# Will this change to a Trainium2 kernel pass its check?

The kernel runs 3 model parts in a row (pe, gru, lumina) on the 8 cores of one Trainium2 chip. It is written with Tile and Bass and kept as a source tree under src/, which a build step joins into one file. The check builds it, runs it in the instruction-level simulator with the race detector on, and compares the outputs with a reference. The source before the change passes.

## The change

~~~diff
--- a/src/common/rope.py
+++ b/src/common/rope.py
@@ -21,19 +21,22 @@
         k.act.after(k.pe, self.turned)
         for i, (angles, out) in enumerate(jobs):
             cols = ps[:, 4 * i * P : (4 * i + angles.shape[1]) * P]
-            self.copied = k.act.mark(nc.scalar.copy(out, cols.rearrange("p (t c b) -> p t c b", c=8, b=16)))
+            self.copied = k.act.mark(nc.scalar.copy(out, cols.rearrange("p (t n) -> p t n", n=P)))
+def by_tile(table, tiles, first, count):
+    return table[:, :].rearrange("p (n t) -> p t n", t=tiles)[:, first : first + count]
 class Turn:
     turned = sin = done = None
 def rotate(k, raw, raw_mark, n, cos, sin, bank, bank_free, t1, t2, outs):
     nc, sb, r = k.nc, k.sb, Turn()
     ps = sb.bank(bank)[:, 0:n]
+    seen = lambda ap: ap.rearrange("p (c i b) -> p c i b", c=8, b=16)
     k.pe.after(*raw_mark)
     k.pe.after(*bank_free)
     r.turned = k.pe.mark(nc.tensor.matmul(ps, lhsT=sb.k_turn[:, :], rhs=raw, start=True, stop=True))
     k.dve.after(*raw_mark)
-    nc.vector.tensor_mul(t1, raw, cos)
+    nc.vector.tensor_mul(seen(t1), seen(raw), cos)
     k.dve.after(k.pe, r.turned)
-    r.sin = k.dve.chain(nc.vector.tensor_mul(t2, ps, sin))
+    r.sin = k.dve.chain(nc.vector.tensor_mul(seen(t2), seen(ps), sin))
     for rows, dst in outs:
         inst = nc.vector.tensor_tensor(out=dst, in0=t1[rows], in1=t2[rows], op=ALU.add)
     r.done = k.dve.mark(inst)
--- a/src/lumina/enter.py
+++ b/src/lumina/enter.py
@@ -44,7 +44,7 @@
         k.pe.after(line, mark)
     batch.done(k.pool)
     angles = rope.Tables(sb.l_angx, BANK_ANGLES)
-    angles.add(k, [(sb.l_angn[:, i], out[:, :].rearrange("p (c s b) -> p s c b", s=2, b=16)) for i, out in enumerate((sb.l_cosT, sb.l_sinT))])
+    angles.add(k, [(sb.l_angn[:, i], rope.by_tile(out, 2, 0, 2)) for i, out in enumerate((sb.l_cosT, sb.l_sinT))])
     return angles.copied
 def blank(k):
     nc, sb = k.nc, k.sb
--- a/src/lumina/layer.py
+++ b/src/lumina/layer.py
@@ -6,6 +6,7 @@
     for key, out, in_ in load.projection_weights(k):
         k.stream.push(key, out, in_, [(k.pe, k.up_done[7])])
 def prefetch_late(k):
+    k.x.arrived(k.sp, "nall")
     for key, out, in_ in load.mlp_weights(k):
         k.stream.push(key, out, in_, [(k.pe, k.down_done)])
 class Beside:
--- a/src/lumina/load.py
+++ b/src/lumina/load.py
@@ -19,5 +19,5 @@
     )]
 def angles(k, batch):
     for i, name in enumerate(("lumina_cos", "lumina_sin")):
-        batch.load(k.nc.gpsimd, k.sb.l_angn[:, i], k.ins[name][:, :].rearrange("(t p) d -> p t d", p=128))
+        batch.load(k.nc.gpsimd, k.sb.l_angn[:, i], k.ins[name][:, :].rearrange("(p t) d -> p t d", t=2))
 
--- a/src/lumina/plan.py
+++ b/src/lumina/plan.py
@@ -60,7 +60,7 @@
 HEADS_USE = (
     "k_mats", "k_eps", "k_minus", "v_cols", "pe_y0", "g_w_o", "g_hC", "g_b_o", "g_y1", "l_mod", "l_g1", "l_g2", "l_nall", "l_hT", "l_cosT", "l_sinT",
     "l_sq", "l_rs", "l_ln", "l_qg", "l_t1", "l_t2", "l_qa", "l_ka", "l_va", "l_PT", "l_lnr", "l_rl", "l_m2", "l_mix", "l_send", "l_recv", "l_w_qkv",
-    "l_w_o",
+    "l_w_o", "l_w_gate", "l_w_up", "l_w_down",
 )
 TAIL_USE = (
     "k_mats", "k_eps", "l_mod", "l_g2", "l_recv", "l_x2", "l_xT", "l_x2b", "l_c", "l_sq2", "l_rstd", "l_h2", "l_h2all", "l_w_gate", "l_w_up",
--- a/src/lumina/project.py
+++ b/src/lumina/project.py
@@ -44,6 +44,7 @@
 def run(k, h, tables, ones):
     sb = k.sb
     raws, squares, turns = {}, {}, {}
+    angles = [t[:, :].rearrange("p (s c b) -> p c s b", s=2, b=16) for t in (sb.l_cosT, sb.l_sinT)]
     plan = packs(sb)
     k.pe.after(k.act, tables)
     raws[0], squares[0] = product(k, 0, h)
@@ -58,6 +59,6 @@
         if i == 1:
             v = values(k, 1, h)
         k.dve.after(k.act, tables)
-        turns[i] = rope.rotate(k, sb.l_qg[:, i], (k.dve, normed[i]), TOKENS, sb.l_cosT[:, :], sb.l_sinT[:, :], i, (k.dve, normed[i]), sb.l_t1[:, i], sb.l_t2[:, i], plan[i][1])
+        turns[i] = rope.rotate(k, sb.l_qg[:, i], (k.dve, normed[i]), TOKENS, angles[0], angles[1], i, (k.dve, normed[i]), sb.l_t1[:, i], sb.l_t2[:, i], plan[i][1])
     return turns, v
 
--- a/src/pe/config.py
+++ b/src/pe/config.py
@@ -8,7 +8,7 @@
 EPS = 1e-5
 SCALE = 0.125
 CHUNKS = ((0, 4, 0, 512, 64, 0), (4, 4, 512, 512, 64, 64), (8, 2, 1024, 256, 32, 128))
-def columns(ap, chunk):
-    _, blocks, at, n, _, _ = chunk
-    return ap[:, at : at + n].rearrange("p (c i b) -> p i c b", c=CORES, i=blocks)
+def angles_of(table, chunk):
+    first, blocks = chunk[0], chunk[1]
+    return table[:, P * first : P * (first + blocks)].rearrange("p (i c b) -> p c i b", c=CORES, b=SLOTS)
 
--- a/src/pe/first.py
+++ b/src/pe/first.py
@@ -1,9 +1,8 @@
 from src.common import rope, tables
 from src.pe import norm, project
-from src.pe.config import CHUNKS, TILES, columns
+from src.pe.config import CHUNKS, TILES
 LAST = {3: 0, 7: 1, 9: 2}
 ROTATE = {8: 0, 10: 1, 12: 2}
-ANGLES = {5: 0, 7: 1, 8: 2}
 IDLE = {1: 3, 2: 3, 3: 3, 7: 2, 9: 2}
 def blank(k):
     nc, sb = k.nc, k.sb
@@ -13,10 +12,13 @@
 def run(k, loads):
     sb = k.sb
     n, p = norm.Norm(), project.Chunks()
-    p.blank = blank(k)
     tables.use(k, tables.GATES)
     loads.consts.done(k.pe)
+    loads.angles.done(k.pool)
     angles = rope.Tables(sb.pe_angx, project.BANK_SPARE)
+    for t0, count in ((0, 4), (4, 4), (8, 2)):
+        angles.add(k, [(sb.pe_angn[:, a, t0 : t0 + count], rope.by_tile(out, TILES, t0, count)) for a, out in enumerate((sb.pe_cosT, sb.pe_sinT))])
+    k.pe.after(k.act, angles.copied)
     norm.stats(k, n, 0, loads.x[0])
     norm.rows(k, n, 0)
     norm.stats(k, n, 1, loads.x[1])
@@ -34,11 +36,8 @@
             norm.turn(k, n, t - 1, (0, 1), project.BANK_SPARE, IDLE.get(t - 1, 0))
         if t == 3:
             scaled, bias = project.fold(k, loads.qkv, loads.early)
-        i = ANGLES.get(t)
-        if i is not None:
-            loads.angles.done(k.pool)
-            c = CHUNKS[i]
-            angles.add(k, [(sb.pe_angn[:, a, c[0] : c[0] + c[1]], columns(out, c)) for a, out in enumerate((sb.pe_cosT, sb.pe_sinT))])
+        if t == 9:
+            p.blank = blank(k)
         i = ROTATE.get(t)
         if i is not None:
             project.turn(k, p, i, CHUNKS[i], angles.copied)
--- a/src/pe/layer.py
+++ b/src/pe/layer.py
@@ -17,9 +17,9 @@
     loads = Loads(k)
     load.x_tiles(k, loads.x)
     consts.load(k, loads.consts)
+    load.angles(k, loads.angles)
     load.projection_weights(k, loads.qkv)
     vectors.load_early(k, loads.early)
-    load.angles(k, loads.angles)
     vectors.load_late(k, loads.late)
     return loads
 def run(k):
--- a/src/pe/load.py
+++ b/src/pe/load.py
@@ -6,7 +6,7 @@
         batches[t].load(k.nc.sync, k.sb.pe_x[:, t], k.ins["pe_x"][t * 128 : (t + 1) * 128, :])
 def angles(k, batch):
     for i, name in enumerate(("pe_cos", "pe_sin")):
-        batch.load(k.nc.scalar, k.sb.pe_angn[:, i], k.ins[name][:, :].rearrange("(t p) d -> p t d", p=128))
+        batch.load(k.nc.scalar, k.sb.pe_angn[:, i], k.ins[name][:, :].rearrange("(p t) d -> p t d", t=TILES))
 def own_rows(k, batch):
     nc, sb = k.nc, k.sb
     x = k.ins["pe_x"][:, :].rearrange("(i c b) d -> c i b d", c=8, b=16)
--- a/src/pe/project.py
+++ b/src/pe/project.py
@@ -1,6 +1,6 @@
 from src.common import rope
 from src.common.names import ACT, ALU, P
-from src.pe.config import CHUNKS, KC
+from src.pe.config import CHUNKS, KC, angles_of
 BANK_Q, BANK_K, BANKS_TURN, BANK_V, BANK_SPARE = 2, 3, (4, 5), 6, 7
 def fold(k, weights, early):
     nc, sb = k.nc, k.sb
@@ -66,7 +66,7 @@
         outs = [(slice(0, 64), dst[0:64, 0, cols]), (slice(64, 128), dst[0:64, 1, cols])]
         before = s.turns.get((i - 1, which))
         s.turns[i, which] = rope.rotate(
-            k, sb.pe_qb[:, which, 0:n], (k.act, s.raw[i, which]), n, sb.pe_cosT[:, cols], sb.pe_sinT[:, cols], BANKS_TURN[which],
+            k, sb.pe_qb[:, which, 0:n], (k.act, s.raw[i, which]), n, angles_of(sb.pe_cosT, chunk), angles_of(sb.pe_sinT, chunk), BANKS_TURN[which],
             (k.dve, before.sin if before else None), sb.pe_t1[:, which, 0:n], sb.pe_t2[:, which, 0:n], outs,
         )
 def values(k, s, i, chunk, mark, bias):
--- a/src/schedule.py
+++ b/src/schedule.py
@@ -10,7 +10,6 @@
     y0, y1, y2 = Rows(k, "y0", 160, 1024), Rows(k, "y1", 96, 768), Rows(k, "y2", 32, 1536)
     with trunk(k, "trunk"):
         y, entry = pe.run(k)
-        lumina.prefetch_late(k)
         beside = lumina.Beside(k)
         def rows_of_y0():
             wide, narrow = mlp.rows(k, y)
@@ -23,6 +22,7 @@
         y0.arrived(k, k.sp)
     y0.store(k, k.outs[0], 10, 0)
     with passage(k, "heads", plan.HEADS_USE, (y1.buf,)):
+        lumina.prefetch_late(k)
         lumina.heads(k, early, beside.angles, x, y1)
         y1.arrived(k, k.sp)
     y1.store(k, k.outs[1], 6, 0)
~~~

## Review

Nothing has been printed yet beyond the change itself. This first listing asks which files stand under src, so that the places where memory, streams and semaphores are set can be opened next.

~~~text
$ wc -l src/*
    1 src/NAME
  206 src/build.py
   34 src/common/arena.py
   30 src/common/consts.py
   26 src/common/exchange.py
   29 src/common/lines.py
    7 src/common/names.py
   43 src/common/norm.py
   19 src/common/results.py
   40 src/common/rope.py
   13 src/common/sections.py
   49 src/common/softmax.py
   23 src/common/stream.py
    6 src/common/tables.py
   57 src/common/vectors.py
    4 src/common/warm.py
    5 src/gru/config.py
   30 src/gru/layer.py
   18 src/gru/load.py
   21 src/gru/output.py
   23 src/gru/plan.py
   27 src/gru/state.py
   98 src/gru/steps.py
   44 src/lumina/attention.py
   10 src/lumina/config.py
   64 src/lumina/enter.py
   31 src/lumina/layer.py
   22 src/lumina/load.py
   51 src/lumina/mlp.py
   39 src/lumina/mod.py
   45 src/lumina/output.py
   68 src/lumina/plan.py
   62 src/lumina/project.py
   19 src/lumina/reduce.py
   35 src/main.py
   84 src/pe/attention.py
   13 src/pe/config.py
   51 src/pe/first.py
   63 src/pe/layer.py
   32 src/pe/load.py
   61 src/pe/mlp.py
   42 src/pe/norm.py
   49 src/pe/output.py
   45 src/pe/plan.py
   82 src/pe/project.py
   34 src/schedule.py
 1855 total
~~~

The listing showed src/schedule.py with 34 lines among the files. This call asks in what order the trunk and heads sections open, and which lines stand around the moved prefetch_late call.

~~~text
$ cat -n src/schedule.py | sed -n '1,34p'
1	from src.common.results import Rows
2	from src.common.sections import passage, trunk
3	from src.gru import layer as gru
4	from src.lumina import enter, plan
5	from src.lumina import layer as lumina
6	from src.pe import layer as pe
7	from src.pe import mlp
8	def run(k):
9	    sb = k.sb
10	    y0, y1, y2 = Rows(k, "y0", 160, 1024), Rows(k, "y1", 96, 768), Rows(k, "y2", 32, 1536)
11	    with trunk(k, "trunk"):
12	        y, entry = pe.run(k)
13	        lumina.prefetch_late(k)
14	        beside = lumina.Beside(k)
15	        def rows_of_y0():
16	            wide, narrow = mlp.rows(k, y)
17	            y0.send(k, 0, 128, sb.pe_y0n[:, 0], (k.act, wide))
18	            y0.send(k, 128, 32, sb.pe_y0n[0:32, 1], (k.dve, narrow))
19	            return (k.act, wide), (k.dve, narrow)
20	        g, late, early = gru.run(k, entry, beside.calls(rows_of_y0))
21	        x = enter.norm_and_send(k, g, late, y0.pieces[-1])
22	        y1.send(k, 64, 32, sb.g_y1[0:32, 1], (k.act, late))
23	        y0.arrived(k, k.sp)
24	    y0.store(k, k.outs[0], 10, 0)
25	    with passage(k, "heads", plan.HEADS_USE, (y1.buf,)):
26	        lumina.heads(k, early, beside.angles, x, y1)
27	        y1.arrived(k, k.sp)
28	    y1.store(k, k.outs[1], 6, 0)
29	    with passage(k, "tail", plan.TAIL_USE, (y2.buf,)):
30	        rows = lumina.tail(k, x)
31	        y2.send(k, 0, 32, sb.l_yn[:, :], (k.act, rows))
32	        k.x.departed(k.pool, k.x.sent)
33	        y2.arrived(k, k.sp)
34	    y2.store(k, k.outs[2], 2, 0)
~~~

The listing showed src/common/stream.py with 23 lines. This call asks which engine issues a pushed load, which semaphore it increments and what a push waits for.

~~~text
$ cat -n src/common/stream.py | sed -n '1,23p'
1	LANES = 6
2	class Stream:
3	    def __init__(self, tc, sp):
4	        self.sp = sp
5	        self.sems = [tc.alloc_semaphore(f"stream_{i}") for i in range(LANES)]
6	        self.count = 0
7	        self.at = {}
8	    def push(self, key, out, in_, free=()):
9	        i, lane = self.count, self.count % LANES
10	        if i >= LANES:
11	            self.sp.e.wait_ge(self.sems[lane], 16 * (i // LANES))
12	        for line, mark in free:
13	            self.sp.after(line, mark)
14	        self.sp.e.dma_start(out=out, in_=in_).then_inc(self.sems[lane], 16)
15	        self.at[key] = i
16	        self.count += 1
17	    def wait(self, line, key):
18	        i = self.at[key]
19	        lane, value = i % LANES, 16 * (i // LANES + 1)
20	        name = f"stream_{lane}"
21	        if line.seen.get(name, 0) < value:
22	            line.e.wait_ge(self.sems[lane], value)
23	            line.seen[name] = value
~~~

The listing showed src/common/sections.py with 13 lines. This call asks what trunk and passage do with the use lists, such as the HEADS_USE tuple that the change lengthens.

~~~text
$ cat -n src/common/sections.py | sed -n '1,13p'
1	from contextlib import contextmanager
2	def trunk(k, name):
3	    return k.tc.tile_critical(name=name)
4	@contextmanager
5	def passage(k, name, uses, buffers=()):
6	    fin = k.tc.alloc_semaphore(f"fin_{name}")
7	    lines = (k.pe, k.act, k.dve, k.pool, k.sp)
8	    done = {(fin, len(lines)): [*k.sb.whole(uses), *(b[:, :, :] for b in buffers)]}
9	    with k.tc.tile_critical(name=name, done=done):
10	        yield
11	        for line in lines:
12	            line.after(line, line.n)
13	            line.e.nop().then_inc(fin, 1)
~~~

The listing showed src/common/rope.py with 40 lines, which the change edits. This call asks how Tables lays out its bank, its staging tile and its waits.

~~~text
$ cat -n src/common/rope.py | sed -n '1,40p'
1	from src.common.names import ALU, P
2	class Tables:
3	    def __init__(self, wide, bank):
4	        self.wide, self.bank, self.turned, self.copied = wide, bank, 0, 0
5	    def add(self, k, jobs):
6	        nc, sb = k.nc, k.sb
7	        k.pool.after(k.pe, self.turned)
8	        for i, (angles, _) in enumerate(jobs):
9	            n = angles.shape[1]
10	            for h in range(2):
11	                src = angles.unsqueeze(3).broadcast_to([P, n, 32, 2])
12	                spread = k.pool.mark(nc.gpsimd.tensor_copy(self.wide[:, 4 * i : 4 * i + n, h], src))
13	        k.pe.after(k.pool, spread)
14	        k.pe.after(k.act, self.copied)
15	        ps = sb.bank_bf(self.bank)
16	        for i, (angles, _) in enumerate(jobs):
17	            for t in range(angles.shape[1]):
18	                src = self.wide[:, 4 * i + t].rearrange("p h i two -> p (h i two)")
19	                inst = nc.tensor.transpose(ps[:, (4 * i + t) * P : (4 * i + t + 1) * P], src, sb.k_ident[:, :])
20	        self.turned = k.pe.mark(inst)
21	        k.act.after(k.pe, self.turned)
22	        for i, (angles, out) in enumerate(jobs):
23	            cols = ps[:, 4 * i * P : (4 * i + angles.shape[1]) * P]
24	            self.copied = k.act.mark(nc.scalar.copy(out, cols.rearrange("p (t c b) -> p t c b", c=8, b=16)))
25	class Turn:
26	    turned = sin = done = None
27	def rotate(k, raw, raw_mark, n, cos, sin, bank, bank_free, t1, t2, outs):
28	    nc, sb, r = k.nc, k.sb, Turn()
29	    ps = sb.bank(bank)[:, 0:n]
30	    k.pe.after(*raw_mark)
31	    k.pe.after(*bank_free)
32	    r.turned = k.pe.mark(nc.tensor.matmul(ps, lhsT=sb.k_turn[:, :], rhs=raw, start=True, stop=True))
33	    k.dve.after(*raw_mark)
34	    nc.vector.tensor_mul(t1, raw, cos)
35	    k.dve.after(k.pe, r.turned)
36	    r.sin = k.dve.chain(nc.vector.tensor_mul(t2, ps, sin))
37	    for rows, dst in outs:
38	        inst = nc.vector.tensor_tensor(out=dst, in0=t1[rows], in1=t2[rows], op=ALU.add)
39	    r.done = k.dve.mark(inst)
40	    return r
~~~

passage marks fin per line. Hazards named: blank moved after the first rotation, PSUM bank 7 sharing, stream lane counts, table layout. What does blank write in src/pe/first.py?

~~~text
$ cat -n src/pe/first.py | sed -n '1,51p'
1	from src.common import rope, tables
2	from src.pe import norm, project
3	from src.pe.config import CHUNKS, TILES, columns
4	LAST = {3: 0, 7: 1, 9: 2}
5	ROTATE = {8: 0, 10: 1, 12: 2}
6	ANGLES = {5: 0, 7: 1, 8: 2}
7	IDLE = {1: 3, 2: 3, 3: 3, 7: 2, 9: 2}
8	def blank(k):
9	    nc, sb = k.nc, k.sb
10	    k.pool.chain(nc.gpsimd.memset(sb.pe_va[:, :, 64:192], 1.0))
11	    k.pool.chain(nc.gpsimd.memset(sb.pe_qa[64:128, :, :], 0.0))
12	    return k.pool.chain(nc.gpsimd.memset(sb.pe_ka[64:128, :, :], 1.0))
13	def run(k, loads):
14	    sb = k.sb
15	    n, p = norm.Norm(), project.Chunks()
16	    p.blank = blank(k)
17	    tables.use(k, tables.GATES)
18	    loads.consts.done(k.pe)
19	    angles = rope.Tables(sb.pe_angx, project.BANK_SPARE)
20	    norm.stats(k, n, 0, loads.x[0])
21	    norm.rows(k, n, 0)
22	    norm.stats(k, n, 1, loads.x[1])
23	    norm.rows(k, n, 1)
24	    norm.scale(k, n, 0)
25	    norm.turn(k, n, 0, (0, 1), project.BANK_SPARE, 10)
26	    marks = {}
27	    for t in range(2, TILES + 3):
28	        if t < TILES:
29	            norm.stats(k, n, t, loads.x[t])
30	            norm.rows(k, n, t)
31	        if t - 1 < TILES:
32	            norm.scale(k, n, t - 1)
33	            k.pe.after(k.act, angles.copied)
34	            norm.turn(k, n, t - 1, (0, 1), project.BANK_SPARE, IDLE.get(t - 1, 0))
35	        if t == 3:
36	            scaled, bias = project.fold(k, loads.qkv, loads.early)
37	        i = ANGLES.get(t)
38	        if i is not None:
39	            loads.angles.done(k.pool)
40	            c = CHUNKS[i]
41	            angles.add(k, [(sb.pe_angn[:, a, c[0] : c[0] + c[1]], columns(out, c)) for a, out in enumerate((sb.pe_cosT, sb.pe_sinT))])
42	        i = ROTATE.get(t)
43	        if i is not None:
44	            project.turn(k, p, i, CHUNKS[i], angles.copied)
45	            project.values(k, p, i, CHUNKS[i], marks[i][2], bias)
46	        i = LAST.get(t - 1)
47	        if i is not None:
48	            marks[i] = project.products(k, p, i, CHUNKS[i], [(k.act, n.copied[t - 1]), (k.dve, scaled)])
49	            project.raw(k, p, i, CHUNKS[i][3], marks[i])
50	    k.norms, p.last, p.angles = n, marks[2][2], angles.copied
51	    return p
~~~

Open hazards remain blank order, bank 7 and the rotated tile bytes. Which tile does src/pe/project.py write in turn, and where do BANK_SPARE and the raw copies stand?

~~~text
$ cat -n src/pe/project.py | sed -n '1,80p'
1	from src.common import rope
2	from src.common.names import ACT, ALU, P
3	from src.pe.config import CHUNKS, KC
4	BANK_Q, BANK_K, BANKS_TURN, BANK_V, BANK_SPARE = 2, 3, (4, 5), 6, 7
5	def fold(k, weights, early):
6	    nc, sb = k.nc, k.sb
7	    weights.done(k.pe)
8	    early.done(k.pe)
9	    ps, pv = sb.bank(BANK_Q), sb.bank(BANK_K)[:, 0:P]
10	    for i in range(2):
11	        for c in range(KC):
12	            nc.tensor.matmul(ps[:, i : i + 1], lhsT=sb.w_qkv[:, i, c], rhs=sb.v_ba[:, c : c + 1], start=(c == 0), stop=False)
13	        inst = nc.tensor.matmul(ps[:, i : i + 1], lhsT=sb.v_bqkv[:, i], rhs=sb.k_ones[0:1, 0:1], start=False, stop=True)
14	    qk = k.pe.mark(inst)
15	    for c in range(KC):
16	        nc.tensor.matmul(pv, lhsT=sb.v_ba[:, c : c + 1].broadcast_to([P, P]), rhs=sb.w_qkv[:, 2, c], start=(c == 0), stop=False)
17	    v = k.pe.mark(nc.tensor.matmul(pv, lhsT=sb.k_ones[0:1, :], rhs=sb.v_bqkv[:, 2], start=False, stop=True))
18	    early.done(k.dve)
19	    gains = k.dve.mark(nc.vector.tensor_copy(sb.v_gaf[:, :], sb.v_ga[:, :]))
20	    k.dve.after(k.pe, qk)
21	    nc.vector.tensor_copy(sb.v_cqk[:, :], ps[:, 0:2])
22	    k.act.after(k.pe, v)
23	    bias = k.act.mark(nc.scalar.copy(sb.pe_cvb[:, :], pv))
24	    k.dve.after(k.pe, v)
25	    k.dve.after(k.dve, gains)
26	    for c in range(KC):
27	        inst = nc.vector.tensor_scalar_mul(sb.w_qkv[:, :, c], sb.w_qkv[:, :, c], sb.v_gaf[:, c : c + 1])
28	    return k.dve.mark(inst), bias
29	class Chunks:
30	    def __init__(self):
31	        self.raw, self.turns, self.values = {}, {}, {}
32	def products(k, s, i, chunk, ready):
33	    nc, sb = k.nc, k.sb
34	    _, _, t0, n, _, _ = chunk
35	    for line, mark in ready:
36	        k.pe.after(line, mark)
37	    marks = []
38	    for which, bank in enumerate((BANK_Q, BANK_K)):
39	        ps = sb.bank(bank)[:, 0:n]
40	        k.pe.after(k.act, s.raw.get((i - 1, which)))
41	        for c in range(KC):
42	            inst = nc.tensor.matmul(ps, lhsT=sb.w_qkv[:, which, c], rhs=sb.pe_hT[:, c, t0 : t0 + n], start=(c == 0), stop=(c == KC - 1))
43	        marks.append(k.pe.mark(inst))
44	    ps = sb.bank(BANK_V)[:, 0:n]
45	    k.pe.after(k.dve, s.values.get(i - 1))
46	    for t in range(n // P):
47	        for c in range(KC):
48	            at = t0 + t * P
49	            inst = nc.tensor.matmul(ps[:, t * P : (t + 1) * P], lhsT=sb.pe_hT[:, c, at : at + P], rhs=sb.w_qkv[:, 2, c], start=(c == 0), stop=(c == KC - 1))
50	    marks.append(k.pe.mark(inst))
51	    return marks
52	def raw(k, s, i, n, marks):
53	    for which, bank in enumerate((BANK_Q, BANK_K)):
54	        k.act.after(k.pe, marks[which])
55	        before = s.turns.get((i - 1, which))
56	        k.act.after(k.dve, before.sin if before else None)
57	        s.raw[i, which] = k.act.mark(
58	            k.nc.scalar.activation(out=k.sb.pe_qb[:, which, 0:n], in_=k.sb.bank(bank)[:, 0:n], func=ACT.Identity, bias=k.sb.v_cqk[:, which : which + 1], scale=1.0)
59	        )
60	def turn(k, s, i, chunk, tables):
61	    sb = k.sb
62	    _, _, t0, n, _, _ = chunk
63	    cols = slice(t0, t0 + n)
64	    k.dve.after(k.act, tables)
65	    for which, dst in enumerate((sb.pe_qa, sb.pe_ka)):
66	        outs = [(slice(0, 64), dst[0:64, 0, cols]), (slice(64, 128), dst[0:64, 1, cols])]
67	        before = s.turns.get((i - 1, which))
68	        s.turns[i, which] = rope.rotate(
69	            k, sb.pe_qb[:, which, 0:n], (k.act, s.raw[i, which]), n, sb.pe_cosT[:, cols], sb.pe_sinT[:, cols], BANKS_TURN[which],
70	            (k.dve, before.sin if before else None), sb.pe_t1[:, which, 0:n], sb.pe_t2[:, which, 0:n], outs,
71	        )
72	def values(k, s, i, chunk, mark, bias):
73	    nc, sb = k.nc, k.sb
74	    _, _, t0, n, _, _ = chunk
75	    ps = sb.bank(BANK_V)[:, 0:n].rearrange("p (t f) -> p t f", f=P)
76	    a, tiles = t0 // P, n // P
77	    k.dve.after(k.pe, mark)
78	    k.dve.after(k.act, bias)
79	    for h, at in ((0, 0), (1, 192)):
80	        add = sb.pe_cvb[:, 64 * h : 64 * h + 64].unsqueeze(1).broadcast_to([P, tiles, 64])
~~~

src/common/stream.py numbers lanes by push order, and prefetch_late moves to a later place. Which lines over the whole of src push to, or wait on, the stream, and which read the blank marks?

~~~text
$ grep -rnE 'stream\.|\.blank|blank\(|prefetch_|down_done|up_done' src
src/main.py:19:        self.up_done = {}
src/pe/first.py:8:def blank(k):
src/pe/first.py:16:    p.blank = blank(k)
src/pe/output.py:30:        k.stream.wait(k.pe, f"w_o{i}")
src/pe/layer.py:30:        k.stream.push(key, out, in_)
src/pe/layer.py:35:        k.stream.push(key, out, in_, [(k.dve, k.norms.rows[TILES - 1])])
src/pe/layer.py:37:        k.stream.push(key, out, in_, [(k.pe, projected.last)])
src/pe/layer.py:45:        k.stream.push(key, out, in_, [(k.dve, x_mark)])
src/pe/layer.py:61:    lumina_layer.prefetch_early(k)
src/pe/mlp.py:16:            k.stream.wait(k.pe, f"w_up{j // 4}")
src/pe/mlp.py:24:            k.up_done[j // 4] = k.pe.n
src/pe/mlp.py:39:                    k.stream.wait(k.pe, f"w_dn{j // 4}")
src/pe/mlp.py:48:    k.down_done = k.pe.n
src/pe/attention.py:64:    k.pe.after(k.pool, p.blank)
src/gru/output.py:11:        k.stream.wait(k.pe, f"g_w_o{i}")
src/gru/layer.py:6:    up = k.up_done
src/gru/layer.py:9:            k.stream.push(key, out, in_, [(k.pe, mark)])
src/gru/steps.py:77:        k.stream.wait(k.pe, f"g_w_in{i}")
src/gru/steps.py:83:        k.stream.wait(k.pe, f"g_w_back{i}")
src/schedule.py:13:        lumina.prefetch_late(k)
src/lumina/output.py:13:        k.stream.wait(k.pe, f"l_w_o{i}")
src/lumina/layer.py:5:def prefetch_early(k):
src/lumina/layer.py:7:        k.stream.push(key, out, in_, [(k.pe, k.up_done[7])])
src/lumina/layer.py:8:def prefetch_late(k):
src/lumina/layer.py:10:        k.stream.push(key, out, in_, [(k.pe, k.down_done)])
src/lumina/layer.py:23:    ones = enter.blank(k)
src/lumina/mlp.py:10:        k.stream.wait(k.pe, key)
src/lumina/mlp.py:29:    k.stream.wait(k.pe, "l_down")
src/lumina/project.py:17:        k.stream.wait(k.pe, key)
src/lumina/project.py:36:    k.stream.wait(k.pe, "l_qkv4")
src/lumina/mod.py:21:    k.stream.wait(k.pe, key)
src/lumina/enter.py:38:    k.pool.after(k.pe, k.down_done)
src/lumina/enter.py:49:def blank(k):
~~~

schedule.py and the grep put prefetch_late last among pushes in both orders; blank and turn use disjoint partitions or columns. The change adds a wait for nall on sp and rewrites the lumina table copies. In src/lumina/enter.py, who sends nall, and which waits precede the table copies?

~~~text
$ cat -n src/lumina/enter.py | sed -n '1,64p'
1	from src.common import consts, norm, rope
2	from src.common.lines import Batch
3	from src.common.names import ALU, P
4	from src.lumina import load, mod
5	from src.lumina.config import EPS, KC, SHIFT_A, XC
6	BANK_X, BANK_N, BANK_ANGLES = 5, 6, 7
7	def turn(k, rows, mark, bank, out, copier):
8	    ps = k.sb.bank_bf(bank)[:, 0 : XC * 32]
9	    k.pe.after(*mark)
10	    for c in range(XC):
11	        inst = k.nc.tensor.transpose(ps[:, c * 32 : (c + 1) * 32], rows[:, c * P : (c + 1) * P], k.sb.k_ident[0:32, 0:32])
12	    copier.after(k.pe, k.pe.mark(inst))
13	    copy = k.nc.scalar.copy if copier is k.act else k.nc.vector.tensor_copy
14	    return copier.mark(copy(out.rearrange("p c t -> p (c t)"), ps))
15	def norm_and_send(k, g, rows_mark, behind):
16	    nc, sb = k.nc, k.sb
17	    y = sb.g_y1[0:32, 1]
18	    k.dve.after(k.act, rows_mark)
19	    for i in range(2):
20	        inst = nc.vector.bn_stats(sb.v_st[0:32, 0, i], y[:, 384 * i : 384 * i + 384])
21	    k.dve.chain(inst)
22	    stats = k.dve.mark(nc.vector.bn_aggr(sb.v_mv[0:32, 0], sb.v_st[0:32, 0].rearrange("p a b -> p (a b)")))
23	    rs = sb.v_rs[0:32, 0:1]
24	    k.pool.after(k.dve, stats)
25	    k.pool.chain(nc.gpsimd.tensor_scalar_add(rs, sb.v_mv[0:32, 0, 1:2], EPS))
26	    root = k.pool.mark(consts.inverse_root(k, rs, 1, 32))
27	    k.dve.after(k.pool, root)
28	    k.dve.after(k.dve, stats)
29	    n = k.dve.mark(nc.vector.tensor_scalar(out=sb.l_n[0:32, :], in0=y, scalar1=sb.v_mv[0:32, 0, 0:1], scalar2=rs, op0=ALU.subtract, op1=ALU.mult))
30	    k.pe.after(k.act, g.heads[6])
31	    k.pe.after(k.dve, g.tails[6])
32	    x = turn(k, y, (k.act, rows_mark), BANK_X, sb.l_xT[:, :, :], k.act)
33	    k.pool.after(k.dve, turn(k, sb.l_n[0:32, :], (k.dve, n), BANK_N, sb.l_nT[:, :, :], k.dve))
34	    k.x.gather("nall", sb.l_nall[:, :, :, :].rearrange("p r c t -> p r (c t)"), sb.l_nT[:, :, :].rearrange("p c t -> p (c t)"), (k.pool, behind))
35	    return x
36	def load_angles(k):
37	    batch = Batch(k.tc, "l_angles")
38	    k.pool.after(k.pe, k.down_done)
39	    load.angles(k, batch)
40	    return batch
41	def tables(k, batch, free):
42	    sb = k.sb
43	    for line, mark in free:
44	        k.pe.after(line, mark)
45	    batch.done(k.pool)
46	    angles = rope.Tables(sb.l_angx, BANK_ANGLES)
47	    angles.add(k, [(sb.l_angn[:, i], out[:, :].rearrange("p (c s b) -> p s c b", s=2, b=16)) for i, out in enumerate((sb.l_cosT, sb.l_sinT))])
48	    return angles.copied
49	def blank(k):
50	    nc, sb = k.nc, k.sb
51	    nc.vector.memset(sb.l_qa[64:128, :, :], 0.0)
52	    nc.vector.memset(sb.l_ka[64:128, :, :], 1.0)
53	    return k.dve.mark(nc.vector.memset(sb.l_va[:, :, :, :], 1.0))
54	def spread(k, gains):
55	    sb, marks = k.sb, []
56	    k.act.after(k.dve, gains)
57	    k.dve.after(k.dve, gains)
58	    for line in (k.dve, k.act):
59	        k.x.arrived(line, "nall")
60	    for c in range(KC):
61	        dst = sb.l_hT[:, c].rearrange("p (r t) -> p r t", t=32)
62	        line = (k.dve, k.act)[c % 2]
63	        marks.append((line, norm.affine(k, line, dst, sb.l_nall[:, :, c % XC], sb.l_g1[:, c : c + 1], mod.vector(k, SHIFT_A, c))))
64	    return marks
~~~

src/pe/attention.py line 64 holds the wait on p.blank. Does any matmul in this file read pe_qa, pe_ka or pe_va before that wait, now that the memsets are issued near the end of the loop?

~~~text
$ cat -n src/pe/attention.py | sed -n '1,80p'
1	from src.common import softmax, tables
2	from src.common.names import AXIS, P
3	from src.pe.config import CHUNKS, SCALE, TILES
4	PIECES = ((0, 640), (640, 640))
5	BANKS_MAX, BANKS_SCORE, BANKS_OUT = (0, 2), (4, 5), (6, 7)
6	JOBS = [(j, h) for j in range(len(CHUNKS)) for h in range(2)]
7	LEAD = 3
8	LATER = (1, 3)
9	class State:
10	    def __init__(self):
11	        self.max_ring, self.score_ring = softmax.Pass(BANKS_MAX), softmax.Pass(BANKS_SCORE)
12	        self.rows, self.scored, self.weighed, self.inverse, self.divided = {}, {}, {}, {}, {}
13	def max_units(k, s, job):
14	    sb, nc = k.sb, k.nc
15	    j, h = job
16	    _, _, t0, n, _, _ = CHUNKS[j]
17	    tiles = n // P
18	    def unit(t, i):
19	        k0, width = PIECES[i]
20	        softmax.max_unit(k, s.max_ring, sb.pe_qa[:, h, t0 + t * P : t0 + (t + 1) * P], sb.pe_ka[:, h], k0, width, sb.pe_m2[:, h, t, i : i + 1])
21	    def finish():
22	        m = sb.pe_m1[:, h, 0:tiles]
23	        k.dve.after(*s.max_ring.read[s.max_ring.count - 1])
24	        mark = k.dve.mark(nc.vector.reduce_max(out=m, in_=sb.pe_m2[:, h, 0:tiles], axis=AXIS.X))
25	        s.rows[job] = softmax.max_rows(k, m, mark, tiles, s.max_ring, sb.pe_qa[64:65, h, t0 : t0 + n])
26	    return [lambda t=t, i=i: unit(t, i) for t in range(tiles) for i in range(2)] + [finish]
27	def score(k, s, job, t):
28	    sb, (j, h) = k.sb, job
29	    _, _, t0, n, _, _ = CHUNKS[j]
30	    probs = (sb.pe_PT0, sb.pe_PT1)[h]
31	    if t == 0:
32	        k.pe.after(k.act, s.rows[job])
33	    free = (k.pe, s.weighed.get((j - 1, h, t)))
34	    s.scored[job, t] = softmax.score_unit(k, s.score_ring, sb.pe_qa[:, h, t0 : t0 + n], sb.pe_ka[:, h, t * P : (t + 1) * P], n, SCALE, probs[:, t, 0:n], free)
35	def value(k, s, job, t):
36	    sb, (j, h) = k.sb, job
37	    n = CHUNKS[j][3]
38	    probs = (sb.pe_PT0, sb.pe_PT1)[h]
39	    if t == 0:
40	        k.pe.after(k.dve, s.divided.get((j - 1, h)))
41	    s.weighed[j, h, t] = softmax.value_unit(k, sb.bank(BANKS_OUT[h])[:, 0:n], sb.pe_va[:, t, h * P : h * P + P], probs[:, t, 0:n], s.scored[job, t], t == 0, t == TILES - 1)
42	def invert(k, s, job):
43	    sb, (j, h) = k.sb, job
44	    n = CHUNKS[j][3]
45	    mine, sums = softmax.halves(h == 1)
46	    k.act.after(k.pe, s.weighed[j, h, TILES - 1])
47	    k.act.after(k.dve, s.divided.get((j - 1, h)))
48	    k.act.chain(softmax.log(k, sb.pe_ln[mine, 0:n], sb.bank(BANKS_OUT[h])[sums, 0:n]))
49	    s.inverse[job] = k.act.mark(softmax.inverse(k, sb.pe_rl[mine, 0:n], sb.pe_ln[mine, 0:n]))
50	def divide(k, s, job):
51	    sb, (j, h) = k.sb, job
52	    _, _, _, n, each, own = CHUNKS[j]
53	    mine = softmax.halves(h == 1)[0]
54	    src = sb.bank(BANKS_OUT[h])[mine, 0:n].rearrange("p (c w) -> p c w", w=each)
55	    rec = sb.pe_rl[mine, 0:n].rearrange("p (c w) -> p c w", w=each)
56	    k.dve.after(k.act, s.inverse[job])
57	    s.divided[job] = k.dve.mark(k.nc.vector.tensor_mul(sb.pe_mix[mine, :, own : own + each], src, rec))
58	    if h == 1:
59	        k.pool.after(k.dve, s.divided[job])
60	        k.x.scatter(f"mix{j}", sb.pe_mixall[:, :, own : own + each], sb.pe_mix[:, :, own : own + each])
61	def run(k, p):
62	    s = State()
63	    k.pe.after(k.dve, p.values[len(CHUNKS) - 1])
64	    k.pe.after(k.pool, p.blank)
65	    tables.use(k, tables.ATTENTION)
66	    maxes = [call for job in JOBS for call in max_units(k, s, job)]
67	    units = [(job, t) for job in JOBS for t in range(TILES)]
68	    later = {}
69	    for _ in range(9 + LEAD):
70	        maxes.pop(0)()
71	    for i in range(len(units) + 2 + LATER[-1]):
72	        if i < len(units):
73	            score(k, s, *units[i])
74	        if maxes:
75	            maxes.pop(0)()
76	        if 2 <= i < len(units) + 2:
77	            job, t = units[i - 2]
78	            value(k, s, job, t)
79	            if t == TILES - 1:
80	                later[i + LATER[0]] = lambda job=job: invert(k, s, job)
~~~

The attention file waits on p.blank at line 64 before its first read. Bank 7 and the pool engine now carry table work before the norm loop. In src/pe/norm.py, which engines do stats, rows, scale and turn use, and which waits guard bank 7 and pe_hn?

~~~text
$ cat -n src/pe/norm.py | sed -n '1,42p'
1	from src.common import consts
2	from src.common.warm import warm
3	from src.common.names import ALU, P
4	from src.pe.config import CHUNKS, EPS, KC
5	class Norm:
6	    def __init__(self):
7	        self.stats, self.roots, self.rows, self.turned, self.copied = {}, {}, {}, {}, {}
8	def stats(k, s, t, x_batch):
9	    nc, sb, slot = k.nc, k.sb, t % 3
10	    x = sb.pe_x[:, t]
11	    x_batch.done(k.dve)
12	    nc.vector.bn_stats(sb.v_st[:, slot, 0], x[:, 0:512])
13	    m = k.dve.mark(nc.vector.bn_stats(sb.v_st[:, slot, 1], x[:, 512:1024]))
14	    k.dve.after(k.dve, m)
15	    s.stats[t] = k.dve.mark(nc.vector.bn_aggr(sb.v_mv[:, slot], sb.v_st[:, slot].rearrange("p a b -> p (a b)")))
16	def rows(k, s, t):
17	    nc, sb, slot = k.nc, k.sb, t % 3
18	    rs = sb.v_rs[:, slot : slot + 1]
19	    k.pool.after(k.dve, s.stats[t])
20	    k.pool.chain(nc.gpsimd.tensor_scalar_add(rs, sb.v_mv[:, slot, 1:2], EPS))
21	    s.roots[t] = k.pool.mark(consts.inverse_root(k, rs, 1))
22	def scale(k, s, t):
23	    nc, sb, slot = k.nc, k.sb, t % 3
24	    k.dve.after(k.pool, s.roots[t])
25	    k.dve.after(k.dve, s.stats[t])
26	    k.dve.after(k.pe, s.turned.get(t - 4))
27	    s.rows[t] = k.dve.mark(
28	        nc.vector.tensor_scalar(out=sb.pe_hn[:, t % 4], in0=sb.pe_x[:, t], scalar1=sb.v_mv[:, slot, 0:1], scalar2=sb.v_rs[:, slot : slot + 1], op0=ALU.subtract, op1=ALU.mult)
29	    )
30	def turn(k, s, t, banks, spare, idle):
31	    nc, sb, bank = k.nc, k.sb, banks[t % 2]
32	    ps = sb.bank_bf(bank).rearrange("p (k t) -> p k t", k=KC)
33	    warm(k, spare, idle)
34	    k.pe.after(k.dve, s.rows[t])
35	    k.pe.after(k.act, s.copied.get(t - 2))
36	    for c in range(KC):
37	        inst = nc.tensor.transpose(ps[:, c], sb.pe_hn[:, t % 4, c:1024:KC], sb.k_ident[:, :])
38	    s.turned[t] = k.pe.mark(inst)
39	    first, blocks, at, n, _, _ = CHUNKS[min(t // 4, 2)]
40	    dst = sb.pe_hT[:, :, at : at + n].rearrange("p k (c i b) -> p k i c b", c=8, i=blocks)[:, :, t - first]
41	    k.act.after(k.pe, s.turned[t])
42	    s.copied[t] = k.act.mark(nc.scalar.copy(dst, ps.rearrange("p k (c b) -> p k c b", b=16)))
~~~

The weights pushed by prefetch_late now start after nall arrives. In src/lumina/mlp.py, which waits guard the reads of l_w_gate, l_w_up and l_w_down in the tail, and on which engine?

~~~text
$ cat -n src/lumina/mlp.py | sed -n '1,51p'
1	from src.common.names import ACT, P
2	from src.lumina import mod, reduce
3	from src.lumina.config import GATE_M, HC, KC, OWN, TOKENS
4	BANKS_GATE, BANKS_UP, BANKS_DOWN, BANK_SUM, BANK_ROWS = (0, 2), (1, 6), (3, 4, 5, 7), 0, 1
5	def hidden(k):
6	    nc, sb = k.nc, k.sb
7	    silu, hid = {}, {}
8	    k.x.arrived(k.pe, "h2")
9	    for key in ("l_gate", "l_up"):
10	        k.stream.wait(k.pe, key)
11	    for j in range(HC):
12	        gate, up = sb.bank(BANKS_GATE[j % 2])[:, 0:TOKENS], sb.bank(BANKS_UP[j % 2])[:, 0:TOKENS]
13	        k.pe.after(k.act, silu.get(j - 2))
14	        for c in range(KC):
15	            inst = nc.tensor.matmul(gate, lhsT=sb.l_w_gate[:, c, j * P : (j + 1) * P], rhs=sb.l_h2all[:, :, c], start=(c == 0), stop=(c == KC - 1))
16	        k.act.after(k.pe, k.pe.mark(inst))
17	        k.act.after(k.dve, hid.get(j - 2))
18	        silu[j] = k.act.mark(nc.scalar.activation(out=sb.l_sg[:, j % 2], in_=gate, func=ACT.Silu))
19	        k.pe.after(k.dve, hid.get(j - 2))
20	        for c in range(KC):
21	            inst = nc.tensor.matmul(up, lhsT=sb.l_w_up[:, c, j * P : (j + 1) * P], rhs=sb.l_h2all[:, :, c], start=(c == 0), stop=(c == KC - 1))
22	        k.dve.after(k.pe, k.pe.mark(inst))
23	        k.dve.after(k.act, silu[j])
24	        hid[j] = k.dve.mark(nc.vector.tensor_mul(sb.l_hid[:, j], sb.l_sg[:, j % 2], up))
25	    return hid
26	def run(k, x2_mark, sent):
27	    nc, sb = k.nc, k.sb
28	    hid = hidden(k)
29	    k.stream.wait(k.pe, "l_down")
30	    spreads = []
31	    for m in range(KC):
32	        ps = sb.bank(BANKS_DOWN[m % 4])[:, 0:TOKENS]
33	        if m >= 4:
34	            k.pe.after(*spreads[m - 4])
35	        for j in range(HC):
36	            k.pe.after(k.dve, hid[j])
37	            inst = nc.tensor.matmul(ps, lhsT=sb.l_w_down[:, j, m * P : (m + 1) * P], rhs=sb.l_hid[:, j], start=(j == 0), stop=(j == HC - 1))
38	        spreads.append(reduce.spread(k, m, ps, k.pe.mark(inst), sent))
39	    reduce.exchange(k, "ff", spreads, "h2")
40	    ff, mark = reduce.total(k, "ff", BANK_SUM, [])
41	    gate = mod.vector(k, GATE_M, 0, KC).unsqueeze(2).broadcast_to([P, KC, OWN])
42	    k.dve.after(k.pe, mark)
43	    k.dve.chain(nc.vector.tensor_mul(sb.l_c2[:, :, :], ff, gate))
44	    k.dve.after(k.dve, x2_mark)
45	    y = k.dve.mark(nc.vector.tensor_add(sb.l_y[:, :, :], sb.l_c2[:, :, :], sb.l_x2[:, :, :]))
46	    ps = sb.bank_bf(BANK_ROWS, 2)[0:32]
47	    k.pe.after(k.dve, y)
48	    for c in range(KC):
49	        inst = nc.tensor.transpose(ps[:, c * P : (c + 1) * P], sb.l_y[:, c], sb.k_ident[:, :])
50	    k.act.after(k.pe, k.pe.mark(inst))
51	    return k.act.mark(nc.scalar.copy(sb.l_yn[:, :], ps[:, 0 : KC * P]))
~~~

src/lumina/mlp.py lines 9, 10 and 29 wait on the stream for the loads. Still unread, among others, are src/pe/project.py lines 81 and 82, src/common/consts.py and the race detector. Does the changed kernel pass?

## Verdict

1. The change loads positions as p*tiles+t, stores tables in natural order, builds pe tables before the loop, moves blank to t=9 and the MLP prefetch into heads.
2. Layout: by_tile puts row n*tiles+t in that column. Both rotations read (c i b), matching pe norm.turn line 40 and the old lumina (c s b).
3. The pe tables need three adds. All precede the loop; project.turn waits for the last copy. Bank 7 and pe_angx stay guarded by rope.py lines 7, 14 and the new PE wait.
4. Blank formerly came first. Its q and k memsets cover partitions 64:128, turns write 0:64; v columns 64:192 miss value offsets 0 and 192, width 64 (lines 79-80). Attention line 64 still waits. Lines 81-82 and detector granularity were unread: open, likely harmless.
5. Prefetch stays last in the stream, so lanes keep their numbers. It waits for down_done.
6. Fin may precede DMA completion, but mlp.py lines 10 and 29 wait on the stream. This weighs most and comes out ordered.
7. The nall wait meets a trunk send on pool, which needs no heads work: no cycle. HEADS_USE names the new tensors.

Forecast: passes.

## The check

~~~text
tile_stack_pe_gru_lumina.py: 44 modules, 1698 lines
Relative error of output 0 in the simulator: 2.944e-03
Relative error of output 1 in the simulator: 3.911e-03
Relative error of output 2 in the simulator: 4.379e-03
1 passed
~~~

## What the pass rests on

The check passed with relative errors up to 4.379e-03. The new PE wait on angles.copied stands before the first turn, whose warm call names bank 7. In src/common/warm.py, which instructions does warm issue and what part of the bank do they write?

~~~text
$ cat -n src/common/warm.py | sed -n '1,4p'
1	def warm(k, bank, count):
2	    rhs = k.sb.k_mats[:, :, :].rearrange("p a b -> p (a b)")
3	    for _ in range(count):
4	        k.nc.tensor.matmul(k.sb.bank(bank), lhsT=k.sb.k_ident[:, :], rhs=rhs, start=True, stop=True)
~~~

The question here is how the changed order in src/pe/first.py reads: which line holds the new PE wait on angles.copied, and does any other PE wait on ACT stand between the third add and the first turn?

~~~text
$ cat -n src/pe/first.py | sed -n '12,50p'
12	def run(k, loads):
13	    sb = k.sb
14	    n, p = norm.Norm(), project.Chunks()
15	    tables.use(k, tables.GATES)
16	    loads.consts.done(k.pe)
17	    loads.angles.done(k.pool)
18	    angles = rope.Tables(sb.pe_angx, project.BANK_SPARE)
19	    for t0, count in ((0, 4), (4, 4), (8, 2)):
20	        angles.add(k, [(sb.pe_angn[:, a, t0 : t0 + count], rope.by_tile(out, TILES, t0, count)) for a, out in enumerate((sb.pe_cosT, sb.pe_sinT))])
21	    k.pe.after(k.act, angles.copied)
22	    norm.stats(k, n, 0, loads.x[0])
23	    norm.rows(k, n, 0)
24	    norm.stats(k, n, 1, loads.x[1])
25	    norm.rows(k, n, 1)
26	    norm.scale(k, n, 0)
27	    norm.turn(k, n, 0, (0, 1), project.BANK_SPARE, 10)
28	    marks = {}
29	    for t in range(2, TILES + 3):
30	        if t < TILES:
31	            norm.stats(k, n, t, loads.x[t])
32	            norm.rows(k, n, t)
33	        if t - 1 < TILES:
34	            norm.scale(k, n, t - 1)
35	            k.pe.after(k.act, angles.copied)
36	            norm.turn(k, n, t - 1, (0, 1), project.BANK_SPARE, IDLE.get(t - 1, 0))
37	        if t == 3:
38	            scaled, bias = project.fold(k, loads.qkv, loads.early)
39	        if t == 9:
40	            p.blank = blank(k)
41	        i = ROTATE.get(t)
42	        if i is not None:
43	            project.turn(k, p, i, CHUNKS[i], angles.copied)
44	            project.values(k, p, i, CHUNKS[i], marks[i][2], bias)
45	        i = LAST.get(t - 1)
46	        if i is not None:
47	            marks[i] = project.products(k, p, i, CHUNKS[i], [(k.act, n.copied[t - 1]), (k.dve, scaled)])
48	            project.raw(k, p, i, CHUNKS[i][3], marks[i])
49	    k.norms, p.last, p.angles = n, marks[2][2], angles.copied
50	    return p
~~~

The other candidate is attention line 64, which waits for the late blank. Which lines of src make PE wait on the pool line, so that one of them could cover blank when that wait is taken away?

~~~text
$ grep -rnE 'pe\.after\(k\.pool|\(k\.pool, |k\.pe\.after\(\*|pe\.after\(line' src
src/pe/norm.py:24:    k.dve.after(k.pool, s.roots[t])
src/pe/output.py:11:        k.pe.after(*free[half])
src/pe/output.py:23:    k.dve.after(k.pool, k.cols)
src/pe/layer.py:40:    silu = mod.condition(k, (k.pool, k.cols))
src/pe/mlp.py:12:        k.pe.after(line, mark)
src/pe/project.py:36:        k.pe.after(line, mark)
src/pe/attention.py:64:    k.pe.after(k.pool, p.blank)
src/gru/output.py:8:        k.pe.after(line, mark)
src/gru/state.py:18:        k.pe.after(line, mark)
src/schedule.py:32:        k.x.departed(k.pool, k.x.sent)
src/common/norm.py:9:        k.pe.after(line, mark)
src/common/rope.py:13:        k.pe.after(k.pool, spread)
src/common/rope.py:33:    k.pe.after(*raw_mark)
src/common/rope.py:34:    k.pe.after(*bank_free)
src/common/softmax.py:9:            k.pe.after(*self.read[u - len(self.banks)])
src/lumina/reduce.py:11:    k.x.scatter(key, k.sb.l_recv[:, :, :], k.sb.l_send[:, :, :, :].rearrange("p s m t -> p s (m t)"), (k.pool, behind))
src/lumina/reduce.py:16:        k.pe.after(line, mark)
src/lumina/output.py:18:            k.pe.after(*spreads[m - 4])
src/lumina/output.py:43:    k.x.gather("h2", sb.l_h2all[:, :, :, :].rearrange("p r c t -> p r (c t)"), sb.l_h2[:, :, :].rearrange("p c t -> p (c t)"), (k.pool, "att"))
src/lumina/mlp.py:34:            k.pe.after(*spreads[m - 4])
src/lumina/project.py:19:        k.pe.after(*h[c])
src/lumina/mod.py:20:    k.pe.after(k.pool, silu)
src/lumina/enter.py:9:    k.pe.after(*mark)
src/lumina/enter.py:27:    k.dve.after(k.pool, root)
src/lumina/enter.py:34:    k.x.gather("nall", sb.l_nall[:, :, :, :].rearrange("p r c t -> p r (c t)"), sb.l_nT[:, :, :].rearrange("p c t -> p (c t)"), (k.pool, behind))
src/lumina/enter.py:44:        k.pe.after(line, mark)
~~~

The lines show that warm writes all of the bank, and that src/pe/first.py line 21 is the one PE wait on ACT between the third add and the first turn at line 27. This trial asks what the check reports when line 21 alone is gone.

Line 21 of src/pe/first.py makes PE wait until ACT has copied the last sin columns out of PSUM bank 7. The first norm.turn at line 27 starts with ten warm matmuls that write all of bank 7, ahead of its own wait on DVE. Without line 21 the next wait on the copies is at line 35, after those matmuls, so PE may overwrite bank 7 while ACT still reads the third group of angles. The race detector should report the unordered PE write and ACT read.

~~~diff
--- a/src/pe/first.py
+++ b/src/pe/first.py
@@ -18,7 +18,6 @@
     angles = rope.Tables(sb.pe_angx, project.BANK_SPARE)
     for t0, count in ((0, 4), (4, 4), (8, 2)):
         angles.add(k, [(sb.pe_angn[:, a, t0 : t0 + count], rope.by_tile(out, TILES, t0, count)) for a, out in enumerate((sb.pe_cosT, sb.pe_sinT))])
-    k.pe.after(k.act, angles.copied)
     norm.stats(k, n, 0, loads.x[0])
     norm.rows(k, n, 0)
     norm.stats(k, n, 1, loads.x[1])
~~~

A data race: the race detector names PSUM bank 7, with the warm matmul of norm.turn as the PE write and the scalar copy in src/common/rope.py as the ACT read.

~~~text
tile_stack_pe_gru_lumina.py: 44 modules, 1697 lines
E   concourse.bass_interp.WorkerRaceCondition: Worker process crashed during simulation: 1 (exit code 1), 2 (exit code 1), 3 (exit code 1), 4 (exit code 1), 5 (exit code 1), 6 (exit code 1), 7 (exit code 1), 8 (exit code 1)
E   Worker 1 raised bass_rust.PsumBankConflict: PSUM bank conflict (core 0): Activation READ(psum_banks) and the earlier PE WRITE(psum_banks) both use PSUM bank 7, partitions 0-31, and nothing orders them: the earlier instruction is PE instruction #21 and engine Activation is only synchronized with PE instructions through #20. Two engines may not access one 2048-byte PSUM bank within the same 32-partition quadrant at the same time, reads included and whether or not their bytes overlap (here partitions 0-127 on PE and 0-127 on Activation): the bank is one single-ported RAM per partition and the hardware does not arbitrate. On trn2 the NEFF runs to completion and NRT reports TRAINIUM_NC_ERROR_TYPE_PSUM_COLLISION (NRT_EXEC_COMPLETED_WITH_ERR, code 1004), a colliding read can return corrupted data and a colliding Activation or DVE write is mostly dropped; measured for every pairing of a PE write, an Activation read or write and a DVE read or write in one block, clean across quadrants and across banks. Order the two with a semaphore wait, or put them on different banks. (neuron-cc's sched
E   Prior Instruction I-363 :  PE Matmult out=[dt.float32@psum_banks_set+3584:[[4096, 128], [1, 512]]] in=[dt.bfloat16@timed_kernel/k_mats_101_set:[[512, 128], [1, 512]], dt.bfloat16@timed_kernel/k_mats_101_set:[[512, 128], [1, 128]]] start_tensor_calc=True stop_tensor_calc=True tile_size=(128, 128) tile_position=(0, 0)  layer=timed_kernel
E   Current Instruction I-341 : ACT TensorCopy wait:S[line_pe]>=3 out=[dt.bfloat16@timed_kernel/pe_cosT_131_set+8:[[1280, 128], [1, 2], [10, 128]]] in=[dt.bfloat16@psum_banks_set+7168:[[8192, 128], [1, 256]]]  update:S[line_act]++1 layer=timed_kernel
E   Prior WRITE AP: PhysicalAccessPattern(ap=[[4096, 128], [1, 512]], offset=3584, dtype=dt.float32, dynamic_ap_info=None, memref='psum_banks', memsetref='psum_banks_set', shape_register=None, bass_ap=None)
E   Current READ AP: PhysicalAccessPattern(ap=[[8192, 128], [1, 256]], offset=7168, dtype=dt.bfloat16, dynamic_ap_info=None, memref='psum_banks', memsetref='psum_banks_set', shape_register=None, bass_ap=None)
E   Prior Instruction Traceback:
E     File "test_sim_stack_pe_gru_lumina.py", line 1161, in test_tile_stack_pe_gru_lumina
E       _rtest()
E     File "test_sim_stack_pe_gru_lumina.py", line 867, in test_tile_stack_pe_gru_lumina
E       _ret = tile_stack_pe_gru_lumina_kernel(tc, ins, outs)
E     File "src/main.py:35, in tile_stack_pe_gru_lumina_kernel
E       schedule__run(k)
E     File "src/schedule.py:12, in schedule__run
E       y, entry = pe_layer__run(k)
E     File "src/pe/layer.py:31, in pe_layer__run
E       projected = pe_first__run(k, loads)
E     File "src/pe/first.py:26, in pe_first__run
E       pe_norm__turn(k, n, 0, (0, 1), pe_project__BANK_SPARE, 10)
E     File "src/pe/norm.py:33, in pe_norm__turn
E       common_warm__warm(k, spare, idle)
E     File "src/common/warm.py:4, in common_warm__warm
E       k.nc.tensor.matmul(k.sb.bank(bank), lhsT=k.sb.k_ident[:, :], rhs=rhs, start=True, stop=True)
E   Current Instruction Traceback:
E     File "test_sim_stack_pe_gru_lumina.py", line 1161, in test_tile_stack_pe_gru_lumina
E       _rtest()
E     File "test_sim_stack_pe_gru_lumina.py", line 867, in test_tile_stack_pe_gru_lumina
E       _ret = tile_stack_pe_gru_lumina_kernel(tc, ins, outs)
E     File "src/main.py:35, in tile_stack_pe_gru_lumina_kernel
E       schedule__run(k)
E     File "src/schedule.py:12, in schedule__run
E       y, entry = pe_layer__run(k)
E     File "src/pe/layer.py:31, in pe_layer__run
E       projected = pe_first__run(k, loads)
E     File "src/pe/first.py:20, in pe_first__run
E       angles.add(k, [(sb.pe_angn[:, a, t0 : t0 + count], common_rope__by_tile(out, pe_config__TILES, t0, count)) for a, out in enumerate((sb.pe_cosT, sb.pe_sinT))])
E     File "src/common/rope.py:24, in add
E       self.copied = k.act.mark(nc.scalar.copy(out, cols.rearrange("p (t n) -> p t n", n=common_names__P)))
E   (The other workers' errors are in this exception's `raised`, and on stderr.)
1 failed
~~~

## Why

In src/pe/first.py the three table additions now precede the loop, and line 21 makes PE wait on line_act for the final copy into pe_sinT. The first norm.turn then starts with ten warm matmuls that write all of PSUM bank 7, from which ACT copies the angles. The changed kernel passed; with only line 21 removed, the run ended in WorkerRaceCondition, with PsumBankConflict between a warm matmul and the third addition's copy into pe_cosT. The runs do not isolate the new table layout, the later blank, or the prefetch moved into heads. In both passing versions of src/pe/first.py, PE waited on angles.copied between the table copies from bank 7 and the next warm matmuls into that bank; the run without this wait failed.

Read before the verdict: src/schedule.py:1-34, src/common/stream.py:1-23, src/common/sections.py:1-13, src/common/rope.py:1-40, src/pe/first.py:1-51, src/pe/project.py:1-80, src/lumina/enter.py:1-64, src/pe/attention.py:1-80, src/pe/norm.py:1-42, src/lumina/mlp.py:1-51.
